# Will this change to a Trainium2 kernel pass its check?

The kernel runs 3 model parts in a row (beit, dsv2, gptneo) on the 8 cores of one Trainium2 chip. It is written with Tile and Bass and kept as a source tree under src/, which a build step joins into one file. The check builds it, runs it in the instruction-level simulator with the race detector on, and compares the outputs with a reference. The source before the change passes.

## The change

~~~diff
--- a/src/beit/attention.py
+++ b/src/beit/attention.py
@@ -26,6 +26,6 @@
     nc.tensor.wait_ge(s.dve, at[2])
     nc.tensor.wait_ge(s.act, at[1])
     at, left = attend(nc, arena, c, s, at, [512] * 8, scores, t.p, t.small[:, 8:40], (3, 7),
-                      lambda n: t.pt[:, n // 4, :, n % 4 * 128:n % 4 * 128 + 128], (0, 2, 4, 6), {0: (5, (2, 3)), 1: (8, (6, 7))}, mix, leave)
+                      lambda n: t.pt[:, n // 4, :, n % 4 * 128:n % 4 * 128 + 128], (0, 1, 2, 4, 5, 6), {0: (5, (2, 3)), 1: (8, (6, 7))}, mix, leave)
     return at
 
--- a/src/beit/loads.py
+++ b/src/beit/loads.py
@@ -11,5 +11,9 @@
     for name, w, key in (("wq", t.wq, "w_q"), ("wk", t.wk, "w_k"), ("wv", t.wv, "w_v"), ("wo", t.wo, "w_o"),
                          ("wup", t.wup, "w_up"), ("wdn", t.wdn, "w_down")):
         out["beit." + name] = (w[:], tiles(ins["beit_" + key][:, :]))
+    out |= {"beit.bob": (t.bob[:], ins["beit_b_o"][:].partition_broadcast(64)),
+            "beit.lsa": (t.lsa[:], ins["beit_ls_a"][:].partition_broadcast(64))}
     return out
+def own_rows(t, ins, pid):
+    return {"beit.xown": (t.xown[:], ins["beit_x"][bass.ds(pid * 64, 64), :])}
 
--- a/src/beit/norm_in.py
+++ b/src/beit/norm_in.py
@@ -1,8 +1,8 @@
 from concourse import mybir
-from src.common import consts
 from src.common.consts import first_column
 from src.common.order import NUMBER
 from src.common.sems import RING
+from src.common.warm import warm
 ALU = mybir.AluOpType
 ACT = mybir.ActivationFunctionType
 ON_ACT = (2, 3, 6, 7)
@@ -35,20 +35,16 @@
             turn = nc.tensor.transpose(out, t.h[:, i, k * 128:(k + 1) * 128], c.eye[:])
             if i == 3 and k % 2:
                 turn.then_inc(s.pe, 1)
-        if i == 2:
-            consts.turn_columns(nc, arena, c, s, "a", 7)
-    nc.vector.wait_ge(s.pe, 1)
-    consts.keep_columns(nc, arena, c, s, "a", 7)
-    nc.scalar.wait_ge(s.dve, 10)
-    nc.vector.wait_ge(s.dve, 10)
+        if i < 3:
+            warm(nc, arena, c, 6, 4)
     for k in range(8):
         src = arena.bank16(k // 2)[:, (k % 2) * 512:(k % 2 + 1) * 512]
         gain, bias = c.cols_a[:, g + k:g + k + 1], c.cols_a[:, b + k:b + k + 1]
         if k in ON_ACT:
-            nc.scalar.wait_ge(s.pe, 2 + k // 2)
+            nc.scalar.wait_ge(s.pe, 1 + k // 2)
             nc.scalar.activation(t.hT[:, k, :], src, ACT.Identity, bias=bias, scale=gain).then_inc(s.act, 1)
         else:
-            nc.vector.wait_ge(s.pe, 2 + k // 2)
+            nc.vector.wait_ge(s.pe, 1 + k // 2)
             nc.vector.tensor_scalar(t.hT[:, k, :], src, gain, bias, ALU.mult, ALU.add).then_inc(s.dve, 1)
-    return 5, 15, 14, 3
+    return 4, 15, 13, 3
 
--- a/src/beit/out_proj.py
+++ b/src/beit/out_proj.py
@@ -1,18 +1,13 @@
-import concourse.bass as bass
 from concourse import mybir
 from src.common.consts import first_column
 from src.common.order import NUMBER
 from src.common.sems import RING
 ALU = mybir.AluOpType
 ACT = mybir.ActivationFunctionType
-def load(nc, t, ins):
-    pid = nc.gpsimd.partition_id()
-    nc.gpsimd.dma_start(t.bob[:], ins["beit_b_o"][:].partition_broadcast(64))
-    nc.gpsimd.dma_start(t.lsa[:], ins["beit_ls_a"][:].partition_broadcast(64))
-    nc.gpsimd.dma_start(t.xown[:], ins["beit_x"][bass.ds(pid * 64, 64), :])
-    return pid
 def residual(nc, c, t, s):
     bd, ls = first_column("beit_b_down"), first_column("beit_ls_m")
+    for load in (NUMBER["beit.xown"], NUMBER["beit.bob"], NUMBER["beit.lsa"]):
+        nc.gpsimd.wait_ge(s.ring[load % RING], 16 * (load // RING + 1))
     nc.gpsimd.tensor_tensor(t.xres[:], t.bob[:], t.lsa[:], ALU.mult).then_inc(s.pool, 1)
     nc.gpsimd.wait_ge(s.pool, 1)
     nc.gpsimd.tensor_tensor(t.xres[:], t.xres[:], t.xown[:], ALU.add).then_inc(s.pool, 1)
--- a/src/beit/qkv.py
+++ b/src/beit/qkv.py
@@ -1,7 +1,7 @@
 from concourse import mybir
 from src.beit import config
 from src.beit.norm_in import ON_ACT
-from src.common.consts import first_column, keep_columns, turn_columns
+from src.common.consts import first_column
 from src.common.order import NUMBER
 from src.common.sems import RING
 ALU = mybir.AluOpType
@@ -35,8 +35,5 @@
     mm.then_inc(s.pe, 1)
     nc.scalar.wait_ge(s.pe, pe + 3)
     nc.scalar.copy(t.v[:, :, :], arena.bank(6).rearrange("p (r e) -> p r e", r=4)).then_inc(s.act, 1)
-    turn_columns(nc, arena, c, s, "b", 7)
-    nc.vector.wait_ge(s.pe, pe + 4)
-    keep_columns(nc, arena, c, s, "b", 7)
-    return pe + 4, act + 2, dve + 2, pool
+    return pe + 3, act + 2, dve + 1, pool
 
--- a/src/beit/stages.py
+++ b/src/beit/stages.py
@@ -1,31 +1,38 @@
 from src.beit import attention as mix
-from src.beit import finish, mlp, norm_in, out_proj, qkv
+from src.beit import finish, loads, mlp, norm_in, out_proj, qkv
 from src.common import consts
 from src.common.exchange import EVERY, gather, scatter
 from src.common.sems import settle
+from src.common.warm import warm
+from src.dsv2 import loads as dsv2_loads
 from src.dsv2 import weights
 def flat(x):
     return x[:].rearrange("p r k c -> p r (k c)")
 def start(k):
-    nc, c, t = k.nc, k.c, k.b
-    nc.scalar.preload_act_table_set("natural_log_exp_and_others")
-    consts.load_columns(nc, c, k.ins, "a", nc.scalar)
+    nc, c, s, t = k.nc, k.c, k.s, k.b
     done = {}
     with k.tc.tile_critical(name="loads_in", done=done):
         k.load(done, "beit.x0", "beit.hank1", [t.x, t.wq, t.wk, t.wv, t.hank])
-    consts.load_columns(nc, c, k.ins, "b", nc.sync)
+    consts.build(nc, c)
+    done = {}
+    with k.tc.tile_critical(name="columns", done=done):
+        nc.scalar.preload_act_table_set("natural_log_exp_and_others")
+        consts.load_columns(nc, c, s, k.ins)
+        at = consts.turn_columns(nc, k.arena, c, s)
+        done[(s.dve, at[2])] = [c.cols_a[:], c.cols_b[:]]
+        at = weights.diagonals(nc, c, k.d, s, at)
+        warm(nc, k.arena, c, 5, 12)
+        settle(done, s, at, [c.rows_a, c.rows_b, c.eye, c.ones, k.d.diag, *[k.arena.banks[i] for i in (5, 6, 7)]])
+    pid = nc.sync.partition_id()
+    k.loads |= loads.own_rows(t, k.ins, pid) | dsv2_loads.own_rows(k.d, k.ins, pid)
     done = {}
     with k.tc.tile_critical(name="loads_out", done=done):
-        k.load(done, "beit.wo", "dsv2.wkvr1", [t.wo, k.d.wqr, k.d.wkvr])
-    consts.build(nc, c)
+        k.load(done, "beit.xown", "dsv2.gates", [t.xown, t.bob, t.lsa, t.wo, k.d.wqr, k.d.wkvr, k.d.cs, k.d.kcs, k.d.gates])
 def residual(k):
-    nc, tc, c, s, t = k.nc, k.tc, k.c, k.s, k.b
-    pid = out_proj.load(nc, t, k.ins)
-    done = {}
-    with tc.tile_critical(name="beit_res", done=done):
-        at = out_proj.residual(nc, c, t, s)
+    c, s, t, done = k.c, k.s, k.b, {}
+    with k.tc.tile_critical(name="beit_res", done=done):
+        at = out_proj.residual(k.nc, c, t, s)
         settle(done, s, at, [t.xres, t.bob, t.lsa, t.xown, t.bls, c.cols_a])
-    return pid
 def attention(k):
     nc, tc, arena, c, s, t = k.nc, k.tc, k.arena, k.c, k.s, k.b
     done = {}
@@ -34,7 +41,7 @@
         at = qkv.run(nc, arena, c, t, s, at)
         at = mix.run(nc, arena, c, t, s, at)
         settle(done, s, at, [t.x, t.h, t.hT, t.stats, t.aggr, t.small, t.wq, t.wk, t.wv, t.qT, t.kT, t.v, t.p, t.pt, t.mixT, t.hank,
-                             c.eye, c.flip, c.rows_a, c.rows_b, c.cols_a, c.cols_b, c.eps6, *arena.banks])
+                             c.eye, c.flip, c.ones, c.cols_a, c.eps6, *arena.banks])
 def feed_forward(k):
     nc, tc, arena, c, s, t = k.nc, k.tc, k.arena, k.c, k.s, k.b
     land = [t.mixr, t.hall0, t.hall1, t.yall0, t.yall1, t.yall2, t.yall3]
@@ -43,7 +50,8 @@
         done = {}
         with tc.tile_critical(name="beit_out", done=done):
             nc.sync.wait_ge(s.pe, 1)
-            k.load(done, "dsv2.wkvr2", "beit.wup", [k.d.wkvr, t.wup])
+            k.load(done, "dsv2.wkvr2", "beit.wdn", [k.d.wkvr, t.wup, t.wdn])
+            warm(nc, arena, c, 4, 8)
             at = out_proj.project(nc, arena, t, s)
             at = weights.fold_query(nc, arena, c, k.d, s, at, range(4))
             at = out_proj.norm(nc, arena, c, t, s, at)
@@ -51,7 +59,7 @@
             done[(s.dve, at[2])] = [t.hs1[:]]
             at = out_proj.turn_residual(nc, arena, c, t, s, at)
             settle(done, s, at, [t.mixr, t.wo, t.lsa, t.xres, t.x1, t.stats, t.aggr, t.small, t.hn, t.x1bT, t.bls, k.d.diag, k.d.wqr, k.d.wqc,
-                                 c.eye, c.eye32, c.cols_a, c.eps6, *arena.banks])
+                                 c.eye, c.eye32, c.ones, c.cols_a, c.eps6, *arena.banks])
         for p in range(2):
             gather(cc, 1 + p, flat((t.hall0, t.hall1)[p]), (t.hs0, t.hs1)[p][:].rearrange("p k c -> p (k c)"))
         done = {}
@@ -64,7 +72,7 @@
         done = {}
         with tc.tile_critical(name="beit_mlp", done=done):
             nc.sync.wait_ge(s.pe, 1)
-            k.load(done, "beit.wdn", "dsv2.wo", [t.wdn, k.d.lift, k.d.wo])
+            k.load(done, "dsv2.lift", "dsv2.wg0", [k.d.lift, k.d.wo, k.d.wg])
             at = mlp.up(nc, arena, c, t, s)
             done[(s.pe, at[0])] = [t.wup[:], t.hall0[:], t.hall1[:]]
             at = mlp.down(nc, arena, t, s, at)
@@ -73,19 +81,20 @@
             settle(done, s, at, [t.wdn, t.hid, c.cols_a, *arena.banks])
         for p in range(4):
             scatter(cc, 3 + p, flat((t.yall0, t.yall1, t.yall2, t.yall3)[p]), flat((t.ysrc0, t.ysrc1, t.ysrc2, t.ysrc3)[p]))
-        nc.scalar.preload_act_table_set("natural_log_exp_and_others")
         done = {}
         with tc.tile_critical(name="beit_end", done=done):
+            nc.scalar.preload_act_table_set("natural_log_exp_and_others")
             at = finish.run(nc, arena, c, t, s)
             done[(s.dve, at[2] - 1)] = [t.h00[:]]
             settle(done, s, at, [t.yall0, t.yall1, t.yall2, t.yall3, t.y0T, t.x1bT, t.sq, t.rinv, t.h01, c.eye, c.ones, c.cols_a, c.eps6,
                                  *[arena.banks[i] for i in (1, 2, 4, 5, 6)]])
+def rows(k):
+    t, s, done = k.b, k.s, {}
+    with k.tc.tile_critical(name="beit_rows", done=done):
+        at = finish.natural(k.nc, k.arena, k.c, t, s)
+        settle(done, s, at, [t.y0T, t.y0, k.c.eye, k.arena.banks[3]])
 def output(k, cc, n):
-    nc, t, s = k.nc, k.b, k.s
-    done = {}
-    with k.tc.tile_critical(name="beit_rows", done=done):
-        at = finish.natural(nc, k.arena, k.c, t, s)
-        settle(done, s, at, [t.y0T, t.y0, k.c.eye, k.arena.banks[3]])
+    nc, t = k.nc, k.b
     gather(cc, n, k.rows0[:, :], t.y0[:], "R p c -> S (R p) c")
     nc.sync.dma_start(k.outs[0][:, :], k.rows0[:, :])
 
--- a/src/common/consts.py
+++ b/src/common/consts.py
@@ -40,17 +40,18 @@
     g.memset(c.eps5[:], 1e-5)
     g.memset(c.mask[:], 0.0)
     g.affine_select(c.mask[:], c.mask[:], [[-1, P]], ALU.is_ge, MASKED, base=0, channel_multiplier=1)
-def load_columns(nc, c, ins, group, engine):
-    rows, at = (c.rows_a if group == "a" else c.rows_b), 0
-    for key, n in COLUMNS[group]:
-        engine.dma_start(rows[at:at + n, :], ins[key][:].rearrange("(k p) -> k p", p=P))
-        at += n
-def turn_columns(nc, arena, c, s, group, bank):
-    n = sum(n for _, n in COLUMNS[group])
-    rows = c.rows_a if group == "a" else c.rows_b
-    nc.tensor.transpose(arena.bank16(bank)[:, 0:n], rows[0:n, :], c.eye[0:n, 0:n]).then_inc(s.pe, 1)
-def keep_columns(nc, arena, c, s, group, bank):
-    n = sum(n for _, n in COLUMNS[group])
-    cols = c.cols_a if group == "a" else c.cols_b
-    nc.vector.tensor_copy(cols[:, 0:n], arena.bank16(bank)[:, 0:n]).then_inc(s.dve, 1)
+def load_columns(nc, c, s, ins):
+    for group, rows, sem in (("a", c.rows_a, s.cols_a), ("b", c.rows_b, s.cols_b)):
+        at = 0
+        for key, n in COLUMNS[group]:
+            nc.scalar.dma_start(rows[at:at + n, :], ins[key][:].rearrange("(k p) -> k p", p=P)).then_inc(sem, 16)
+            at += n
+def turn_columns(nc, arena, c, s):
+    for i, (group, rows, cols, sem, bank) in enumerate((("a", c.rows_a, c.cols_a, s.cols_a, 7), ("b", c.rows_b, c.cols_b, s.cols_b, 6))):
+        n, out = sum(n for _, n in COLUMNS[group]), arena.bank16(bank)
+        nc.tensor.wait_ge(sem, 16 * len(COLUMNS[group]))
+        nc.tensor.transpose(out[:, 0:n], rows[0:n, :], c.eye[0:n, 0:n]).then_inc(s.pe, 1)
+        nc.vector.wait_ge(s.pe, i + 1)
+        nc.vector.tensor_copy(cols[:, 0:n], out[:, 0:n]).then_inc(s.dve, 1)
+    return 2, 0, 2, 0
 
--- a/src/common/order.py
+++ b/src/common/order.py
@@ -1,11 +1,12 @@
 ORDER = (
     "beit.x0", "beit.x1", "beit.x2", "beit.x3", "beit.wq", "beit.wk", "beit.wv", "beit.hank0", "beit.hank1",
-    "beit.wo", "dsv2.wqr", "dsv2.wkvr0", "dsv2.wkvr1",
-    "dsv2.wkvr2", "dsv2.wkvr3", "beit.wup",
-    "beit.wdn", "dsv2.lift", "dsv2.wo",
-    "gptneo.k0", "gptneo.k1", "dsv2.wg0", "dsv2.wu0",
+    "beit.xown", "beit.bob", "beit.lsa", "beit.wo", "dsv2.wqr", "dsv2.wkvr0", "dsv2.wkvr1",
+    "dsv2.cs0", "dsv2.cs1", "dsv2.cs2", "dsv2.cs3", "dsv2.kcs0", "dsv2.kcs1", "dsv2.kcs2", "dsv2.kcs3", "dsv2.gates",
+    "dsv2.wkvr2", "dsv2.wkvr3", "beit.wup", "beit.wdn",
+    "dsv2.lift", "dsv2.wo", "dsv2.wg0",
+    "gptneo.k0", "gptneo.k1", "dsv2.wu0",
     "dsv2.wg1", "dsv2.sg1", "dsv2.wu1", "dsv2.su1", "dsv2.wd0", "dsv2.wd1", "dsv2.wd2", "dsv2.wd3",
-    "gptneo.wq", "gptneo.wk", "gptneo.wv", "gptneo.v0", "gptneo.v1", "gptneo.wo",
+    "gptneo.wq", "gptneo.wk", "gptneo.wv", "gptneo.v0", "gptneo.v1", "gptneo.wo", "gptneo.bo",
 )
 NUMBER = {name: n for n, name in enumerate(ORDER)}
 
--- a/src/common/sems.py
+++ b/src/common/sems.py
@@ -2,6 +2,7 @@
 class Sems:
     def __init__(self, tc):
         self.pe, self.act, self.dve, self.pool, self.sp = (tc.alloc_semaphore(n) for n in ("pe", "act", "dve", "pool", "sp"))
+        self.cols_a, self.cols_b = tc.alloc_semaphore("cols_a"), tc.alloc_semaphore("cols_b")
         self.ring = [tc.alloc_semaphore(f"ring{i}") for i in range(RING)]
 def settle(done, s, at, tensors):
     for sem, value in zip((s.pe, s.act, s.dve, s.pool), at):
--- /dev/null
+++ b/src/common/warm.py
@@ -0,0 +1,4 @@
+def warm(nc, arena, c, bank, n):
+    for _ in range(n):
+        nc.tensor.matmul(arena.bank(bank), c.ones[:], c.eye[:].unsqueeze(1).broadcast_to([128, 4, 128]), start=True, stop=True)
+
--- a/src/dsv2/loads.py
+++ b/src/dsv2/loads.py
@@ -1,3 +1,4 @@
+import concourse.bass as bass
 from src.dsv2.config import SPLIT
 def tiles(ap):
     return ap.rearrange("(k p) n -> p k n", p=128)
@@ -18,5 +19,12 @@
     out["dsv2.wd1"] = (t.wd[0:64, 5, :], down[0, 640:704, :])
     out["dsv2.wd2"] = (t.wd[64:128, 5, :], shared[0:64, :])
     out["dsv2.wd3"] = (t.wd[0:112, 6, :], shared[64:176, :])
+    for q in range(4):
+        table = ins["dsv2_cos" if q < 2 else "dsv2_sin"]
+        out[f"dsv2.cs{q}"] = (t.cs[:, :, q * 32:(q + 1) * 32], table[:, :].rearrange("(i p) c -> p i c", p=128))
+    out["dsv2.gates"] = (t.gates[:, 0, :], ins["dsv2_gates"][:, 0].partition_broadcast(128))
     return out
+def own_rows(t, ins, pid):
+    own = bass.ds((pid * 64 + 256) % 384, 64)
+    return {f"dsv2.kcs{q}": (t.kcs[:, q * 32:(q + 1) * 32], ins["dsv2_cos" if q < 2 else "dsv2_sin"][own, :]) for q in range(4)}
 
--- a/src/dsv2/stages.py
+++ b/src/dsv2/stages.py
@@ -2,16 +2,12 @@
 from src.beit import stages as beit
 from src.common.exchange import EVERY, gather, scatter
 from src.common.sems import settle
+from src.common.warm import warm
 from src.dsv2 import attention as mix
 from src.dsv2 import config, down as out_sums, experts as hidden, finish as total, latents, lift, out_proj, query, weights
 from src.gptneo import stages as gptneo
 def start(k):
     nc, c, s, t = k.nc, k.c, k.s, k.d
-    weights.load_tables(nc, t, k.ins)
-    done = {}
-    with k.tc.tile_critical(name="dsv2_diag", done=done):
-        at = weights.diagonals(nc, c, t, s)
-        settle(done, s, at, [t.diag, c.eye, c.cols_b])
     done = {}
     with k.tc.tile_critical(name="dsv2_tables", done=done):
         at = weights.tables(nc, k.arena, c, t, s, config.SCALE)
@@ -19,50 +15,54 @@
 def attention(k):
     nc, tc, arena, c, s, t, b = k.nc, k.tc, k.arena, k.c, k.s, k.d, k.b
     land = [t.hT0, t.hT1, t.resid, t.lat, t.mix0, t.mix1]
-    with tc.collective(replica_groups=EVERY, shared_outs=[x[:] for x in land] + [k.rows0[:, :]], sems=7) as cc:
+    with tc.collective(replica_groups=EVERY, shared_outs=[x[:] for x in land], sems=6) as cc:
         for n, (dst, src) in enumerate(((t.hT0, b.h00), (t.hT1, b.h01))):
             gather(cc, n, beit.flat(dst), src[:].rearrange("p k c -> p (k c)"))
         scatter(cc, 2, beit.flat(t.resid), b.y0T[:].rearrange("p d (s k) c -> p (d s) (k c)", k=2))
         done = {}
         with tc.tile_critical(name="dsv2_entry", done=done):
             at = latents.project(nc, arena, c, t, s, (b.h00, b.h01))
+            warm(nc, arena, c, 6, 6)
             query.first_half(nc, arena, t)
             at = latents.turn(nc, arena, c, t, s, at)
             done[(s.dve, at[2])] = [t.lsrc[:]]
             at = query.second_half(nc, arena, t, s, at)
             settle(done, s, at, [b.h00, b.h01, t.wkvc, t.wqc, t.latn, t.ktmp, t.krot, t.kcs, t.small, t.hT0, t.hT1, t.qn, t.qr, t.qtab,
-                                 c.eye, c.cols_b, c.eps6, *[arena.banks[i] for i in (0, 1, 2, 3, 4, 5, 7)]])
+                                 c.eye, c.ones, c.cols_b, c.eps6, *arena.banks])
         gather(cc, 3, beit.flat(t.lat), t.lsrc[:].rearrange("p k c -> p (k c)"))
-        beit.output(k, cc, 6)
+        beit.rows(k)
         done = {}
         with tc.tile_critical(name="dsv2_mix", done=done):
             nc.sync.wait_ge(s.pe, 1)
-            k.load(done, "gptneo.k0", "dsv2.wu0", [k.g.kp, t.wg, t.wu])
+            k.load(done, "gptneo.k0", "dsv2.wu0", [k.g.kp, t.wu])
+            warm(nc, arena, c, 0, 10)
             at = lift.run(nc, arena, t, s)
             at, first = mix.run(nc, arena, c, t, s, at)
             done[(s.act, first)] = [t.mixs0[:]]
             settle(done, s, at, [t.lat, t.latv, t.lift, t.kn, t.v, t.qn, t.qr, t.p, t.pt, t.small, t.mixs1, t.resid, t.residg,
-                                 c.eye, c.mask, c.cols_b, *arena.banks])
+                                 c.eye, c.ones, c.mask, c.cols_b, *arena.banks])
         for h, (dst, src) in enumerate(((t.mix0, t.mixs0), (t.mix1, t.mixs1))):
             gather(cc, 4 + h, dst[:], src[:])
 def experts(k):
     nc, tc, arena, c, s, t = k.nc, k.tc, k.arena, k.c, k.s, k.d
-    with tc.collective(replica_groups=EVERY, shared_outs=[x[:] for x in (t.xg0, t.xg1, t.ssall, t.x2all)], sems=4) as cc:
+    with tc.collective(replica_groups=EVERY, shared_outs=[x[:] for x in (t.xg0, t.xg1, t.ssall, t.x2all)] + [k.rows0[:, :]], sems=5) as cc:
         done = {}
         with tc.tile_critical(name="dsv2_out", done=done):
+            warm(nc, arena, c, 3, 14)
             at = out_proj.run(nc, arena, c, t, s)
             done.update({(s.dve, 1): [t.xgs0[:]], (s.dve, 4): [t.xgs1[:]], (s.dve, 5): [t.x2T[:]]})
-            settle(done, s, at, [t.wo, t.mix0, t.mix1, t.resid, t.residg, t.x2T, t.sq, t.ssrow, c.ones, c.cols_b,
-                                 *[arena.banks[i] for i in (0, 1, 2)]])
+            settle(done, s, at, [t.wo, t.mix0, t.mix1, t.resid, t.residg, t.x2T, t.sq, t.ssrow, c.ones, c.eye, c.cols_b,
+                                 *[arena.banks[i] for i in (0, 1, 2, 3)]])
         gather(cc, 0, t.xg0[:], t.xgs0[:])
         gather(cc, 1, t.xg1[:], t.xgs1[:])
         gather(cc, 2, t.ssall[:], t.ssrow[:], "R p c -> S (R p) c")
         gather(cc, 3, t.x2all[:], t.x2T[:, :, 368:384], "R p m c -> S p R m c")
+        beit.output(k, cc, 4)
     gptneo.keys(k)
     done = {}
     with tc.tile_critical(name="dsv2_up", done=done):
         nc.sync.wait_ge(s.pe, 1)
-        k.load(done, "dsv2.wg1", "gptneo.wo", [t.wg, t.wu, t.wd, k.g.wq, k.g.wk, k.g.wv, k.g.vp, k.g.wo])
+        k.load(done, "dsv2.wg1", "gptneo.bo", [t.wg, t.wu, t.wd, k.g.wq, k.g.wk, k.g.wv, k.g.vp, k.g.wo, k.g.bo])
         at = hidden.up(nc, arena, c, t, s)
         settle(done, s, at, [t.xg0, t.xg1, t.wg, t.wu, t.ssall, t.rst, t.rstg, t.gates, t.t1, t.t2, t.sil, t.hid, c.ones32, c.eps6,
                              *[arena.banks[i] for i in range(5)]])
@@ -79,20 +79,22 @@
         at = out_sums.last_tokens(nc, arena, t, s)
         settle(done, s, at, [t.hid, t.wd, t.y16s, *[arena.banks[i] for i in (4, 5, 6, 7)]])
     gather(cc, 0, t.y16all[:], t.y16s[:], "R p c -> S (R p) c")
-def down(k, cc, m):
+def down(k, m, receivers):
     nc, arena, s, t = k.nc, k.arena, k.s, k.d
     done = {}
     with k.tc.tile_critical(name=f"dsv2_down{m}", done=done):
-        at = out_sums.piece(nc, arena, t, s, m, range(8))
+        at = out_sums.piece(nc, arena, t, s, m, receivers)
         settle(done, s, at, [t.hid, t.wd, (t.ysrc0, t.ysrc1)[m], *[arena.banks[i] for i in range(4)]])
+def spread(k, cc, m):
+    t = k.d
     scatter(cc, 1 + m, (t.yall0, t.yall1)[m][:], (t.ysrc0, t.ysrc1)[m][:])
-def finish(k, cc):
+def finish(k, m):
     nc, arena, s, t = k.nc, k.arena, k.s, k.d
-    for m in range(2):
-        done = {}
-        with k.tc.tile_critical(name=f"dsv2_end{m}", done=done):
-            at = total.run(nc, arena, k.c, t, s, m)
-            settle(done, s, at, [(t.yall0, t.yall1)[m], t.x2T, t.y1T, t.y1n, k.c.eye, arena.banks[4 + m], arena.banks[6 + m]])
-    gather(cc, 3, k.rows1[:, :].rearrange("(a p) c -> p a c", p=128), t.y1n[:], "R p a c -> S p a (R c)")
-    nc.sync.dma_start(k.outs[1][:, :], k.rows1[:, :])
+    done = {}
+    with k.tc.tile_critical(name=f"dsv2_end{m}", done=done):
+        at = total.run(nc, arena, k.c, t, s, m)
+        settle(done, s, at, [(t.yall0, t.yall1)[m], t.x2T, t.y1T, t.y1n, k.c.eye, arena.banks[4 + m], arena.banks[6 + m]])
+def output(k, cc):
+    gather(cc, 3, k.rows1[:, :].rearrange("(a p) c -> p a c", p=128), k.d.y1n[:], "R p a c -> S p a (R c)")
+    k.nc.sync.dma_start(k.outs[1][:, :], k.rows1[:, :])
 
--- a/src/dsv2/weights.py
+++ b/src/dsv2/weights.py
@@ -1,24 +1,17 @@
-import concourse.bass as bass
 from concourse import mybir
 from src.common.consts import first_column
 from src.common.order import NUMBER
 from src.common.sems import RING
 ALU = mybir.AluOpType
 ACT = mybir.ActivationFunctionType
-def load_tables(nc, t, ins):
-    pid = nc.sync.partition_id()
-    own = bass.ds((pid * 64 + 256) % 384, 64)
-    for q in range(4):
-        src = ins["dsv2_cos" if q < 2 else "dsv2_sin"]
-        nc.sync.dma_start(t.cs[:, :, q * 32:(q + 1) * 32], src[:, :].rearrange("(i p) c -> p i c", p=128))
-        nc.sync.dma_start(t.kcs[:, q * 32:(q + 1) * 32], src[own, :])
-    nc.sync.dma_start(t.gates[:, 0, :], ins["dsv2_gates"][:, 0].partition_broadcast(128))
-def diagonals(nc, c, t, s):
+def diagonals(nc, c, t, s, at):
+    pe, act, dve, pool = at
     g = first_column("dsv2_g_a")
+    nc.vector.wait_ge(s.dve, dve)
     for k in range(16):
-        d = nc.gpsimd.tensor_scalar(t.diag[:, k, :], c.eye[:], c.cols_b[:, g + k:g + k + 1], None, ALU.mult)
-    d.then_inc(s.pool, 1)
-    return 0, 0, 0, 1
+        d = nc.vector.tensor_scalar(t.diag[:, k, :], c.eye[:], c.cols_b[:, g + k:g + k + 1], None, ALU.mult)
+    d.then_inc(s.dve, 1)
+    return pe, act, dve + 1, pool
 def fold_query(nc, arena, c, t, s, at, tiles):
     pe, act, dve, pool = at
     load = NUMBER["dsv2.wqr"]
@@ -57,6 +50,9 @@
     nc.gpsimd.tensor_copy(w[:, :, :, 224:256], w[:, :, :, 128:160]).then_inc(s.pool, 1)
     return pe, act, dve, pool + 1
 def tables(nc, arena, c, t, s, scale):
+    for name in ("cs0", "cs1", "cs2", "cs3", "kcs0", "kcs1", "kcs2", "kcs3", "gates"):
+        load = NUMBER["dsv2." + name]
+        nc.gpsimd.wait_ge(s.ring[load % RING], 16 * (load // RING + 1))
     nc.gpsimd.tensor_scalar(t.cs[:, :, 64:96], t.cs[:, :, 64:96], -1.0, None, ALU.mult).then_inc(s.pool, 1)
     nc.gpsimd.tensor_scalar(t.kcs[:, 64:96], t.kcs[:, 64:96], -1.0, None, ALU.mult)
     nc.gpsimd.tensor_copy(t.gates[0:64, 1, :], t.gates[0:64, 0, :]).then_inc(s.pool, 1)
--- a/src/gptneo/loads.py
+++ b/src/gptneo/loads.py
@@ -7,5 +7,6 @@
             out[f"gptneo.{name}{h}"] = (w[:, h, :, :], ins[key][:, h, :, :].rearrange("b s e -> s b e"))
     for name, w in (("wq", t.wq), ("wk", t.wk), ("wv", t.wv), ("wo", t.wo)):
         out["gptneo." + name] = (w[:], tiles(ins["gptneo_w_" + name[1]][:, :]))
+    out["gptneo.bo"] = (t.bo[:], ins["gptneo_b_o"][:].partition_broadcast(16))
     return out
 
--- a/src/gptneo/out_proj.py
+++ b/src/gptneo/out_proj.py
@@ -15,6 +15,8 @@
         for m in range(2 if k == 0 else 0):
             nc.tensor.matmul(out[:, m * 128:(m + 1) * 128], t.xr[:, m, :], c.eye[:], start=False, stop=False)
     mm.then_inc(s.pe, 1)
+    load = NUMBER["gptneo.bo"]
+    nc.vector.wait_ge(s.ring[load % RING], 16 * (load // RING + 1))
     nc.vector.wait_ge(s.pe, 1)
     nc.vector.tensor_tensor(t.o[:], out, t.bo[:], ALU.add).then_inc(s.dve, 1)
     return 1, 0, 1, 0
--- a/src/gptneo/stages.py
+++ b/src/gptneo/stages.py
@@ -14,28 +14,33 @@
     with k.tc.tile_critical(name="gptneo_keys", done=done):
         at = weights.turn_keys(nc, arena, c, t, s)
         settle(done, s, at, [t.kp, c.eye, arena.banks[5], arena.banks[6]])
-def projections(k, pid):
+def normed(k):
     nc, tc, arena, c, s, t = k.nc, k.tc, k.arena, k.c, k.s, k.g
-    nc.gpsimd.dma_start(t.bo[:], k.ins["gptneo_b_o"][:].partition_broadcast(16))
     done = {}
     with tc.tile_critical(name="gptneo_norm", done=done):
+        nc.scalar.preload_act_table_set("natural_log_exp_and_others")
         at = norm.gathered(nc, arena, t, k.d, s)
         at = norm.run(nc, arena, c, t, s, at)
         settle(done, s, at, [k.d.y16all, k.d.x2all, t.sel, t.xT, t.sums, t.cen, t.sq, t.hT, c.ones32, c.cols_b, c.eps5,
                              *[arena.banks[i] for i in (4, 5, 6)]])
     done = {}
     with tc.tile_critical(name="gptneo_own", done=done):
-        at = out_proj.own_residual(nc, t, s, pid)
+        at = out_proj.own_residual(nc, t, s, k.pid)
         settle(done, s, at, [t.xT, t.xr])
+def projections(k):
+    nc, tc, arena, s, t = k.nc, k.tc, k.arena, k.s, k.g
+    done = {}
+    with tc.tile_critical(name="gptneo_qkv", done=done):
+        at = qkv.run(nc, arena, t, s)
+        settle(done, s, at, [t.wq, t.wk, t.wv, t.hT, t.qf, t.qb, t.prod, t.vn, *[arena.banks[i] for i in (4, 5, 6)]])
 def attention(k, cc):
     nc, tc, arena, c, s, t = k.nc, k.tc, k.arena, k.c, k.s, k.g
     done = {}
     with tc.tile_critical(name="gptneo_mix", done=done):
-        at = qkv.run(nc, arena, t, s)
-        at = mix.scores(nc, arena, c, t, s, at)
+        at = mix.scores(nc, arena, c, t, s, (0, 0, 0, 0))
         at = mix.softmax(nc, arena, c, t, s, at)
         at = mix.mix(nc, arena, c, t, s, at)
-        settle(done, s, at, [t.wq, t.wk, t.wv, t.hT, t.qf, t.qb, t.prod, t.vn, t.kp, t.vp, t.sT, t.small, t.p, t.diag, t.pT, t.mix,
+        settle(done, s, at, [t.qb, t.prod, t.vn, t.kp, t.vp, t.sT, t.small, t.p, t.diag, t.pT, t.mix,
                              c.eye, c.eye32, c.ones32, *[arena.banks[i] for i in (4, 5, 6, 7)]])
     gather(cc, 4, t.mixall[:], t.mix[:])
 def output(k, cc):
--- a/src/schedule.py
+++ b/src/schedule.py
@@ -16,6 +16,7 @@
         self.arena = Arena(tc.nc)
         self.c = Names(self.arena, consts.TABLE)
         self.s = Sems(tc)
+        self.pid = tc.nc.gpsimd.partition_id()
         self.b = Names(self.arena, beit_plan.TABLE)
         self.d = Names(self.arena, dsv2_plan.TABLE)
         self.g = Names(self.arena, gptneo_plan.TABLE)
@@ -29,7 +30,7 @@
     k = Kernel(tc, ins, outs)
     beit.start(k)
     beit.attention(k)
-    pid = beit.residual(k)
+    beit.residual(k)
     dsv2.start(k)
     gptneo.start(k)
     beit.feed_forward(k)
@@ -37,10 +38,16 @@
     dsv2.experts(k)
     with dsv2.sums(k) as cc:
         dsv2.last_tokens(k, cc)
-        dsv2.down(k, cc, 0)
-        gptneo.projections(k, pid)
-        dsv2.down(k, cc, 1)
+        dsv2.down(k, 0, range(8))
+        dsv2.spread(k, cc, 0)
+        gptneo.normed(k)
+        dsv2.down(k, 1, range(4))
+        gptneo.projections(k)
+        dsv2.finish(k, 0)
+        dsv2.down(k, 1, range(4, 8))
+        dsv2.spread(k, cc, 1)
         gptneo.attention(k, cc)
-        dsv2.finish(k, cc)
+        dsv2.finish(k, 1)
+        dsv2.output(k, cc)
         gptneo.output(k, cc)
 
~~~

## Review

The diff adds names such as beit.xown, dsv2.cs0 and gptneo.bo to ORDER in src/common/order.py and passes them to k.load, while new waits use s.ring[load % RING]. The Kernel class lies around the hunk of src/schedule.py at line 16. Question: how does Kernel.load issue a range of loads, when is k.loads built, and which engine and semaphores does it use?

~~~text
$ cat -n src/schedule.py | sed -n '1,60p'
1	from src.beit import stages as beit
2	from src.common import consts, stream
3	from src.common.arena import BF16, Arena, Names
4	from src.common.sems import Sems
5	from src.dsv2 import stages as dsv2
6	from src.dsv2 import loads as dsv2_loads
7	from src.dsv2 import plan as dsv2_plan
8	from src.beit import loads as beit_loads
9	from src.beit import plan as beit_plan
10	from src.gptneo import loads as gptneo_loads
11	from src.gptneo import plan as gptneo_plan
12	from src.gptneo import stages as gptneo
13	class Kernel:
14	    def __init__(self, tc, ins, outs):
15	        self.tc, self.nc, self.ins, self.outs = tc, tc.nc, ins, outs
16	        self.arena = Arena(tc.nc)
17	        self.c = Names(self.arena, consts.TABLE)
18	        self.s = Sems(tc)
19	        self.b = Names(self.arena, beit_plan.TABLE)
20	        self.d = Names(self.arena, dsv2_plan.TABLE)
21	        self.g = Names(self.arena, gptneo_plan.TABLE)
22	        self.rows0 = tc.nc.dram_tensor("y0_rows", [512, 1024], BF16)
23	        self.rows1 = tc.nc.dram_tensor("y1_rows", [384, 2048], BF16)
24	        self.loads = beit_loads.loads(self.b, ins) | dsv2_loads.loads(self.d, ins) | gptneo_loads.loads(self.g, ins)
25	    def load(self, done, first, last, tensors):
26	        stream.issue(self.nc, self.s, self.loads, first, last)
27	        done[(self.s.sp, 1)] = [x[:] for x in tensors]
28	def run(tc, ins, outs):
29	    k = Kernel(tc, ins, outs)
30	    beit.start(k)
31	    beit.attention(k)
32	    pid = beit.residual(k)
33	    dsv2.start(k)
34	    gptneo.start(k)
35	    beit.feed_forward(k)
36	    dsv2.attention(k)
37	    dsv2.experts(k)
38	    with dsv2.sums(k) as cc:
39	        dsv2.last_tokens(k, cc)
40	        dsv2.down(k, cc, 0)
41	        gptneo.projections(k, pid)
42	        dsv2.down(k, cc, 1)
43	        gptneo.attention(k, cc)
44	        dsv2.finish(k, cc)
45	        gptneo.output(k, cc)
~~~

Lines 25-27 showed that Kernel.load calls stream.issue and puts the tiles under (s.sp, 1) in done; k.loads is merged on line 24; those lines did not show the engine or the ring semaphores. The import on line 2 points to src/common/stream.py. Question: how does stream.issue use ring slots, which engine issues, and what does it wait for before a slot is used again?

~~~text
$ cat -n src/common/stream.py | sed -n '1,40p'
1	from src.common.order import NUMBER, ORDER
2	from src.common.sems import RING
3	def issue(nc, s, loads, first, last):
4	    for n in range(NUMBER[first], NUMBER[last] + 1):
5	        dst, src = loads[ORDER[n]]
6	        if n >= RING:
7	            nc.sync.wait_ge(s.ring[n % RING], 16 * (n // RING))
8	        nc.sync.dma_start(dst, src).then_inc(s.ring[n % RING], 16)
9	    nc.sync.nop().then_inc(s.sp, 1)
~~~

stream.issue issues on nc.sync, waits for the slot's previous round when n is at least RING, and increments s.sp once after the last issue, not after arrival. The diff adds a wait with NUMBER and RING to src/gptneo/out_proj.py without touching its imports. Question: does this file already import both names, and what do its semaphores and bo access look like around the hunk?

~~~text
$ cat -n src/gptneo/out_proj.py | sed -n '1,30p'
1	import concourse.bass as bass
2	from concourse import mybir
3	from src.common.order import NUMBER
4	from src.common.sems import RING
5	ALU = mybir.AluOpType
6	def own_residual(nc, t, s, pid):
7	    nc.gpsimd.tensor_copy(t.xr[:], t.xT[:, bass.ds(pid * 2, 2), :]).then_inc(s.pool, 1)
8	    return 0, 0, 0, 1
9	def run(nc, arena, c, t, s):
10	    out = arena.bank(5, 256, rows=16)
11	    load = NUMBER["gptneo.wo"]
12	    nc.tensor.wait_ge(s.ring[load % RING], 16 * (load // RING + 1))
13	    for k in range(16):
14	        mm = nc.tensor.matmul(out, t.mixall[:, k // 2, (k % 2) * 16:(k % 2) * 16 + 16], t.wo[:, k, :], start=k == 0, stop=k == 15)
15	        for m in range(2 if k == 0 else 0):
16	            nc.tensor.matmul(out[:, m * 128:(m + 1) * 128], t.xr[:, m, :], c.eye[:], start=False, stop=False)
17	    mm.then_inc(s.pe, 1)
18	    nc.vector.wait_ge(s.pe, 1)
19	    nc.vector.tensor_tensor(t.o[:], out, t.bo[:], ALU.add).then_inc(s.dve, 1)
20	    return 1, 0, 1, 0
~~~

Lines 3-4 of src/gptneo/out_proj.py import both names, so the new wait on gptneo.bo resolves there. Hazards named: early loads of wdn, wg, bo, cs, gates and bob, and early diag, may land on live bytes; ring counts; the 6-part attend call; PSUM banks. Question: where do the plan tables place the tiles wdn, wg, bo, cs, kcs, gates, diag, xown, bob, lsa, and what is RING?

~~~text
$ grep -rnE '^RING|plan\.py|^\s*\(?"(wdn|wup|wg|wu|bo|cs|kcs|gates|diag|xown|bob|lsa|lift|wo|rows_a|rows_b|wkvr|x|h|hT|y0|y0T|p|pt|hall0|mixr|eye|ones|cols_a)"' src
src/common/sems.py:1:RING = 24
src/beit/loads.py:12:                         ("wup", t.wup, "w_up"), ("wdn", t.wdn, "w_down")):
~~~

The pattern showed RING = 24 in src/common/sems.py line 1 but no placement line, so the tables have another form; where the tiles lie is still open. Question: what form do the TABLE entries in the dsv2 plan take, and where do cs, kcs, gates, diag, wg, wo and lift lie there? src/schedule.py line 7 names this module.

~~~text
$ grep -rnE . src/dsv2/plan.py
1:from src.common.arena import BF16, F32
2:TABLE = {
3:    "dsv2.wqr": ("raw", 0, [128, 16, 384], BF16),
4:    "dsv2.wkvr": ("raw", 12288, [128, 16, 576], BF16),
5:    "dsv2.wqc": ("attn", 0, [128, 8, 512], BF16),
6:    "dsv2.wkvc": ("attn", 8192, [128, 8, 576], BF16),
7:    "dsv2.lift": ("attn", 17408, [128, 4, 512], BF16),
8:    "dsv2.wo": ("attn", 21504, [128, 16, 256], BF16),
9:    "dsv2.wg": ("gate", 0, [128, 16, 880], BF16),
10:    "dsv2.wu": ("up", 0, [128, 16, 880], BF16),
11:    "dsv2.wd": ("down", 0, [128, 7, 2048], BF16),
12:    "dsv2.diag": ("act", 2048, [128, 16, 128], BF16),
13:    "dsv2.qtab": ("const", 3200, [128, 384], F32),
14:    "dsv2.cs": ("const", 4736, [128, 3, 128], BF16),
15:    "dsv2.kcs": ("const", 5504, [64, 128], BF16),
16:    "dsv2.gates": ("const", 5760, [128, 2, 384], BF16),
17:    "dsv2.lsrc": ("const", 7296, [128, 5, 64], BF16),
18:    "dsv2.latn": ("const", 7936, [64, 512], BF16),
19:    "dsv2.krot": ("const", 8960, [64, 2, 64], BF16),
20:    "dsv2.ktmp": ("const", 9216, [64, 2, 64], F32),
21:    "dsv2.small": ("const", 9728, [128, 64], F32),
22:    "dsv2.hT0": ("early", 0, [128, 8, 4, 64], BF16),
23:    "dsv2.hT1": ("early", 4096, [128, 8, 4, 64], BF16),
24:    "dsv2.lat": ("early", 8192, [128, 8, 5, 64], BF16),
25:    "dsv2.mix0": ("early", 13312, [128, 8, 384], BF16),
26:    "dsv2.mix1": ("early", 19456, [128, 8, 384], BF16),
27:    "dsv2.resid": ("early", 25600, [128, 8, 2, 64], BF16),
28:    "dsv2.qn": ("early", 27648, [128, 2, 384], BF16),
29:    "dsv2.qr": ("early", 29184, [128, 2, 384], BF16),
30:    "dsv2.kn": ("early", 30720, [128, 2, 384], BF16),
31:    "dsv2.v": ("early", 32256, [128, 3, 256], BF16),
32:    "dsv2.pt": ("early", 33792, [128, 2, 3, 384], BF16),
33:    "dsv2.p": ("early", 38400, [128, 3, 384], BF16),
34:    "dsv2.latv": ("act", 2048, [128, 4, 384], BF16),
35:    "dsv2.mixs0": ("act", 5120, [128, 384], BF16),
36:    "dsv2.mixs1": ("act", 5888, [128, 384], BF16),
37:    "dsv2.x2T": ("raw", 24576, [128, 2, 384], F32),
38:    "dsv2.residg": ("act", 6656, [128, 2, 384], BF16),
39:    "dsv2.xgs0": ("act", 8192, [128, 384], BF16),
40:    "dsv2.xgs1": ("act", 8960, [128, 384], BF16),
(61 lines in all)
~~~

Tiles lie in regions at byte offsets: dsv2.diag takes act 2048 to 6144 (16*128*2 bytes), dsv2.cs const from 4736, dsv2.gates const 5760 to 7296, dsv2.wg gate 0 to 28160. diag and wg now get filled earlier. src/schedule.py line 9 names the beit plan. Question: which beit tiles share act, gate, const or raw bytes, and where do wdn, bob, lsa, xown lie?

~~~text
$ cat -n src/beit/plan.py | sed -n '1,75p'
1	from src.common.arena import BF16, F32
2	TABLE = {
3	    "beit.wq": ("early", 0, [128, 8, 128], BF16),
4	    "beit.wk": ("early", 2048, [128, 8, 128], BF16),
5	    "beit.wv": ("early", 4096, [128, 8, 128], BF16),
6	    "beit.wo": ("early", 6144, [128, 8, 1024], BF16),
7	    "beit.wup": ("early", 22528, [128, 8, 512], BF16),
8	    "beit.wdn": ("early", 30720, [128, 4, 1024], BF16),
9	    "beit.hank": ("early", 38912, [128, 2, 896], BF16),
10	    "beit.x": ("down", 0, [128, 4, 1024], BF16),
11	    "beit.h": ("down", 8192, [128, 4, 1024], BF16),
12	    "beit.hT": ("down", 16384, [128, 8, 512], BF16),
13	    "beit.qT": ("down", 24576, [128, 512], BF16),
14	    "beit.kT": ("down", 25600, [128, 512], BF16),
15	    "beit.v": ("down", 26624, [128, 4, 128], BF16),
16	    "beit.mixT": ("down", 27648, [128, 512], BF16),
17	    "beit.pt": ("down", 8192, [128, 2, 4, 512], BF16),
18	    "beit.p": ("gate", 0, [128, 3, 512], BF16),
19	    "beit.x1": ("down", 16384, [64, 1024], F32),
20	    "beit.hn": ("down", 20480, [64, 1024], BF16),
21	    "beit.bob": ("up", 0, [64, 1024], BF16),
22	    "beit.xown": ("up", 2048, [64, 1024], BF16),
23	    "beit.lsa": ("up", 4096, [64, 1024], BF16),
24	    "beit.xres": ("up", 6144, [64, 1024], F32),
25	    "beit.hs0": ("act", 8192, [128, 4, 64], BF16),
26	    "beit.hs1": ("act", 8704, [128, 4, 64], BF16),
27	    "beit.x1bT": ("act", 9216, [128, 8, 64], F32),
28	    "beit.hall0": ("up", 10240, [128, 8, 4, 64], BF16),
29	    "beit.hall1": ("up", 14336, [128, 8, 4, 64], BF16),
30	    "beit.yall0": ("up", 18432, [128, 8, 2, 64], BF16),
31	    "beit.yall1": ("up", 20480, [128, 8, 2, 64], BF16),
32	    "beit.yall2": ("up", 22528, [128, 8, 2, 64], BF16),
33	    "beit.yall3": ("up", 24576, [128, 8, 2, 64], BF16),
34	    "beit.mixr": ("up", 26624, [128, 8, 64], BF16),
35	    "beit.ysrc0": ("down", 8192, [128, 8, 2, 64], BF16),
36	    "beit.ysrc1": ("down", 10240, [128, 8, 2, 64], BF16),
37	    "beit.ysrc2": ("down", 12288, [128, 8, 2, 64], BF16),
38	    "beit.ysrc3": ("down", 14336, [128, 8, 2, 64], BF16),
39	    "beit.hid": ("down", 24576, [128, 4, 512], BF16),
40	    "beit.y0T": ("act", 11264, [128, 2, 8, 64], BF16),
41	    "beit.h00": ("act", 8192, [128, 4, 64], BF16),
42	    "beit.h01": ("act", 8704, [128, 4, 64], BF16),
43	    "beit.y0": ("act", 0, [64, 1024], BF16),
44	    "beit.sq": ("act", 6656, [128, 512], BF16),
45	    "beit.rinv": ("act", 13312, [128, 64], F32),
46	    "beit.stats": ("act", 13568, [128, 4, 2, 6], F32),
47	    "beit.aggr": ("act", 13760, [128, 4, 2], F32),
48	    "beit.small": ("act", 13824, [128, 64], F32),
49	    "beit.bls": ("act", 14080, [128, 8], F32),
50	}
~~~

beit.wdn lies at early 30720 to 38912 with beit.hank directly after it; bob, xown and lsa fill up 0 to 6144; in act, beit.stats starts at 13568, clear of diag; beit.p overlaps wg in gate. Question: where in const do rows_a, rows_b, ones, eye and the columns lie against dsv2.cs at 4736, and when does consts.build write ones and eye? The diff's consts hunk points here.

~~~text
$ cat -n src/common/consts.py | sed -n '1,45p'
1	from concourse import mybir
2	from src.common.arena import BF16, F32, P
3	ALU = mybir.AluOpType
4	MASKED = -(2.0 ** 100)
5	TABLE = {
6	    "const.eye": ("const", 0, [P, P], BF16),
7	    "const.flip": ("const", 256, [P, P], BF16),
8	    "const.ones": ("const", 512, [P, P], BF16),
9	    "const.mask": ("const", 768, [P, P], BF16),
10	    "const.eye32": ("const", 1024, [P, P], F32),
11	    "const.ones32": ("const", 1536, [P, P], F32),
12	    "const.rows_a": ("const", 2048, [P, P], BF16),
13	    "const.rows_b": ("const", 2304, [P, P], BF16),
14	    "const.cols_a": ("const", 2560, [P, 64], F32),
15	    "const.cols_b": ("const", 2816, [P, 64], F32),
16	    "const.eps6": ("const", 3072, [P, 1], F32),
17	    "const.eps5": ("const", 3104, [P, 1], F32),
18	}
19	COLUMNS = {
20	    "a": [("beit_g_a", 8), ("beit_b_a", 8), ("beit_b_q", 1), ("beit_b_k", 1), ("beit_b_v", 1), ("beit_g_m", 8),
21	          ("beit_b_m", 8), ("beit_b_up", 4), ("beit_b_down", 8), ("beit_ls_m", 8)],
22	    "b": [("dsv2_g_a", 16), ("dsv2_g_c", 4), ("dsv2_g_m", 2), ("gptneo_g_a", 16), ("gptneo_b_a", 16)],
23	}
24	def first_column(name):
25	    for group in COLUMNS.values():
26	        at = 0
27	        for key, n in group:
28	            if key == name:
29	                return at
30	            at += n
31	    raise KeyError(name)
32	def build(nc, c):
33	    g = nc.gpsimd
34	    g.memset(c.ones[:], 1.0)
35	    g.memset(c.ones32[:], 1.0)
36	    g.affine_select(c.eye[:], c.ones[:], [[-1, P]], ALU.is_equal, 0.0, base=0, channel_multiplier=1)
37	    g.affine_select(c.flip[:], c.ones[:], [[1, P]], ALU.is_equal, 0.0, base=1 - P, channel_multiplier=1)
38	    g.affine_select(c.eye32[:], c.ones32[:], [[-1, P]], ALU.is_equal, 0.0, base=0, channel_multiplier=1)
39	    g.memset(c.eps6[:], 1e-6)
40	    g.memset(c.eps5[:], 1e-5)
41	    g.memset(c.mask[:], 0.0)
42	    g.affine_select(c.mask[:], c.mask[:], [[-1, P]], ALU.is_ge, MASKED, base=0, channel_multiplier=1)
43	def load_columns(nc, c, ins, group, engine):
44	    rows, at = (c.rows_a if group == "a" else c.rows_b), 0
45	    for key, n in COLUMNS[group]:
~~~

const tiles end at eps5, 3104, so rows_a and rows_b (2048 to 2560) clear cs at 4736; consts.build writes eye and ones on gpsimd. Moved lifetimes remain open: beit.y0 (act 0 to 2048) must now live past dsv2_out, gptneo.bo loads at dsv2_up, y1n precedes gptneo_mix. Question: which later dsv2 and gptneo tiles overlap those bytes?

~~~text
$ grep -rnE '"gptneo\.[a-zA-Z0-9]+": \(|"dsv2\.(sq|ssrow|ssall|x2all|xg[01]|y1T|y1n|y16[a-z]+|yall[01]|ysrc[01])": \(' src
src/gptneo/plan.py:3:    "gptneo.wq": ("raw", 0, [128, 16, 256], BF16),
src/gptneo/plan.py:4:    "gptneo.wk": ("raw", 8192, [128, 16, 256], BF16),
src/gptneo/plan.py:5:    "gptneo.wv": ("raw", 16384, [128, 16, 256], BF16),
src/gptneo/plan.py:6:    "gptneo.kp": ("attn", 0, [128, 2, 16, 128], BF16),
src/gptneo/plan.py:7:    "gptneo.vp": ("attn", 8192, [128, 2, 16, 128], BF16),
src/gptneo/plan.py:8:    "gptneo.wo": ("attn", 16384, [128, 16, 256], BF16),
src/gptneo/plan.py:9:    "gptneo.bo": ("attn", 24576, [16, 256], BF16),
src/gptneo/plan.py:10:    "gptneo.sel": ("const", 9984, [128, 16], BF16),
src/gptneo/plan.py:11:    "gptneo.oall": ("gate", 16384, [16, 8, 256], BF16),
src/gptneo/plan.py:12:    "gptneo.mixall": ("gate", 20480, [128, 8, 32], BF16),
src/gptneo/plan.py:13:    "gptneo.xT": ("up", 0, [128, 16, 16], BF16),
src/gptneo/plan.py:14:    "gptneo.cen": ("up", 512, [128, 16, 16], F32),
src/gptneo/plan.py:15:    "gptneo.sq": ("up", 1536, [128, 16, 16], F32),
src/gptneo/plan.py:16:    "gptneo.hT": ("up", 2560, [128, 16, 16], BF16),
src/gptneo/plan.py:17:    "gptneo.sums": ("up", 3072, [128, 4, 16], F32),
src/gptneo/plan.py:18:    "gptneo.qf": ("up", 3328, [128, 32], F32),
src/gptneo/plan.py:19:    "gptneo.qb": ("up", 3456, [128, 32], BF16),
src/gptneo/plan.py:20:    "gptneo.vn": ("up", 3520, [128, 32], F32),
src/gptneo/plan.py:21:    "gptneo.prod": ("up", 3648, [128, 32], F32),
src/gptneo/plan.py:22:    "gptneo.sT": ("up", 3776, [128, 32], F32),
src/gptneo/plan.py:23:    "gptneo.pT": ("up", 3904, [128, 32], BF16),
src/gptneo/plan.py:24:    "gptneo.mix": ("up", 3968, [128, 32], BF16),
src/gptneo/plan.py:25:    "gptneo.small": ("up", 4032, [32, 16], F32),
src/gptneo/plan.py:26:    "gptneo.diag": ("up", 4096, [32, 32], F32),
src/gptneo/plan.py:27:    "gptneo.p": ("up", 4224, [32, 128], BF16),
src/gptneo/plan.py:28:    "gptneo.o": ("up", 4480, [16, 256], BF16),
src/gptneo/plan.py:29:    "gptneo.xr": ("up", 4992, [128, 2, 16], BF16),
src/dsv2/plan.py:41:    "dsv2.sq": ("act", 9728, [128, 2, 384], BF16),
src/dsv2/plan.py:42:    "dsv2.ssrow": ("act", 11264, [1, 384], F32),
src/dsv2/plan.py:43:    "dsv2.xg0": ("early", 0, [128, 8, 384], BF16),
src/dsv2/plan.py:44:    "dsv2.xg1": ("early", 6144, [128, 8, 384], BF16),
src/dsv2/plan.py:45:    "dsv2.x2all": ("early", 12288, [128, 8, 2, 16], F32),
src/dsv2/plan.py:46:    "dsv2.ssall": ("early", 40960, [8, 384], F32),
src/dsv2/plan.py:53:    "dsv2.ysrc0": ("early", 13312, [128, 8, 384], BF16),
src/dsv2/plan.py:54:    "dsv2.ysrc1": ("early", 19456, [128, 8, 384], BF16),
src/dsv2/plan.py:55:    "dsv2.yall0": ("gate", 0, [128, 8, 384], BF16),
src/dsv2/plan.py:56:    "dsv2.yall1": ("gate", 6144, [128, 8, 384], BF16),
src/dsv2/plan.py:57:    "dsv2.y16all": ("gate", 12288, [128, 2048], BF16),
src/dsv2/plan.py:58:    "dsv2.y16s": ("gate", 20992, [16, 2048], BF16),
src/dsv2/plan.py:59:    "dsv2.y1T": ("gate", 25088, [128, 2, 384], BF16),
(41 lines in all)
~~~

act below 2048 holds none of the printed later tiles; sq and ssrow start at 9728 and 11264, though dsv2 plan lines 47 to 52 stay unread. bo (attn 24576) overlaps dsv2.wo, read before dsv2_up. The attend hunk widens a tuple to six entries. Question: which engine does that tuple pick, and are its counts derived from it?

~~~text
$ grep -rnE 'def (attend|bank|bank16)|from .*attend|wait_ge|then_inc\(s\.(pe|act|dve|pool)|for (n|j|i|q|r|x) in|if n|else|left|(act|dve|pool|pe)[a-z_]* = ' src/common
src/common/arena.py:21:        self.banks = [nc.alloc_psum_tensor(f"bank{i}", [P, 512], F32) for i in range(8)]
src/common/arena.py:24:        size = (2 if dtype == BF16 else 4)
src/common/arena.py:25:        for n in shape[1:]:
src/common/arena.py:29:    def bank(self, i, cols=512, rows=P):
src/common/arena.py:31:    def bank16(self, i):
src/common/stream.py:4:    for n in range(NUMBER[first], NUMBER[last] + 1):
src/common/stream.py:6:        if n >= RING:
src/common/stream.py:7:            nc.sync.wait_ge(s.ring[n % RING], 16 * (n // RING))
src/common/consts.py:44:    rows, at = (c.rows_a if group == "a" else c.rows_b), 0
src/common/consts.py:50:    rows = c.rows_a if group == "a" else c.rows_b
src/common/consts.py:51:    nc.tensor.transpose(arena.bank16(bank)[:, 0:n], rows[0:n, :], c.eye[0:n, 0:n]).then_inc(s.pe, 1)
src/common/consts.py:54:    cols = c.cols_a if group == "a" else c.cols_b
src/common/consts.py:55:    nc.vector.tensor_copy(cols[:, 0:n], arena.bank16(bank)[:, 0:n]).then_inc(s.dve, 1)
src/common/sems.py:4:        self.pe, self.act, self.dve, self.pool, self.sp = (tc.alloc_semaphore(n) for n in ("pe", "act", "dve", "pool", "sp"))
src/common/sems.py:5:        self.ring = [tc.alloc_semaphore(f"ring{i}") for i in range(RING)]
src/common/sems.py:9:            done.setdefault((sem, value), []).extend(x[:] for x in tensors)
src/common/softmax.py:5:def attend(nc, arena, c, s, at, widths, scores, p, m, turned, dst, on_act, after, mix, leave):
src/common/softmax.py:6:    pe, act, dve, pool = at
src/common/softmax.py:8:    of_scores, of_exp, evac, left, due = {}, {}, {}, {}, []
src/common/softmax.py:9:    for n in range(3):
src/common/softmax.py:13:    for n in range(-1, count + 1):
src/common/softmax.py:14:        if n + 1 < count:
src/common/softmax.py:16:            nc.vector.wait_ge(s.pe, of_scores[n + 1])
src/common/softmax.py:17:            nc.vector.tensor_reduce(m[:, k:k + 1], sb, AX.X, ALU.max, negate=True).then_inc(s.dve, 1)
src/common/softmax.py:19:            nc.scalar.wait_ge(s.dve, dve)
src/common/softmax.py:20:            nc.scalar.activation(pn, sb, ACT.Exp, bias=m[:, k:k + 1], scale=1.0, accum_out=m[:, k + 1:k + 2]).then_inc(s.act, 1)
src/common/softmax.py:25:            nc.vector.wait_ge(s.act, of_exp[n])
src/common/softmax.py:26:            nc.vector.reciprocal(m[:, k + 2:k + 3], m[:, k + 1:k + 2]).then_inc(s.dve, 1)
src/common/softmax.py:27:            nc.vector.wait_ge(s.dve, dve + 1)
src/common/softmax.py:28:            nc.vector.tensor_scalar(pn, pn, m[:, k + 2:k + 3], None, ALU.mult).then_inc(s.dve, 1)
src/common/softmax.py:30:            nc.tensor.wait_ge(s.dve, dve)
src/common/softmax.py:31:            if n >= 2:
src/common/softmax.py:32:                nc.tensor.wait_ge(*evac[n - 2])
src/common/softmax.py:34:            for r in range(w // 128):
src/common/softmax.py:36:            turn.then_inc(s.pe, 1)
src/common/softmax.py:39:            if n + 3 < count:
src/common/softmax.py:44:            nc.scalar.wait_ge(s.pe, ready)
src/common/softmax.py:47:            left[h] = act
src/common/softmax.py:49:        if n >= 1:
src/common/softmax.py:52:            if n - 1 in on_act:
(53 lines in all)
~~~

In softmax.py, attend's tuple is on_act, and line 52 chooses by n - 1 in on_act; the derivation of evac counts was not shown. Names from the hunks remain: the new ring waits for cs, kcs and gates are on gpsimd, gptneo_mix drops qf and starts at zero counts, piece gets half the receivers in down 1. Question: which engines read these tiles, and which lines use receivers?

~~~text
$ grep -rnE 'nc\.[a-z]+\..*t\.(kcs|cs|gates|qf|qb|prod|vn|lsa|xown|bob)\[|receivers|def (piece|tables|scores)|"dsv2\.(y1n|hid|t1|t2|sil|rst|rstg)"' src
src/gptneo/attention.py:7:def scores(nc, arena, c, t, s, at):
src/gptneo/attention.py:12:        mm = nc.tensor.matmul(sT[:, n:n + 1], t.kp[:, n // 16, n % 16, :], t.qb[:, n:n + 1], start=True, stop=True)
src/gptneo/attention.py:14:    nc.tensor.matmul(new, t.prod[:], c.ones32[:, 0:1], start=True, stop=True).then_inc(s.pe, 1)
src/gptneo/attention.py:59:    nc.vector.tensor_tensor(t.vn[:], share, t.vn[:], ALU.mult).then_inc(s.dve, 1)
src/gptneo/attention.py:62:    nc.vector.tensor_tensor(t.mix[:], out, t.vn[:], ALU.add).then_inc(s.dve, 1)
src/gptneo/qkv.py:17:    nc.vector.tensor_scalar(t.qf[:], arena.bank(BANKS[0], 32), SCALE, None, ALU.mult).then_inc(s.dve, 1)
src/gptneo/qkv.py:19:    nc.vector.tensor_copy(t.qb[:], t.qf[:]).then_inc(s.dve, 1)
src/gptneo/qkv.py:21:    nc.vector.tensor_tensor(t.prod[:], arena.bank(BANKS[1], 32), t.qf[:], ALU.mult).then_inc(s.dve, 1)
src/gptneo/qkv.py:23:    nc.scalar.copy(t.vn[:], arena.bank(BANKS[2], 32)).then_inc(s.act, 1)
src/beit/attention.py:11:    def scores(n):
src/beit/out_proj.py:10:    nc.gpsimd.dma_start(t.bob[:], ins["beit_b_o"][:].partition_broadcast(64))
src/beit/out_proj.py:11:    nc.gpsimd.dma_start(t.lsa[:], ins["beit_ls_a"][:].partition_broadcast(64))
src/beit/out_proj.py:12:    nc.gpsimd.dma_start(t.xown[:], ins["beit_x"][bass.ds(pid * 64, 64), :])
src/beit/out_proj.py:16:    nc.gpsimd.tensor_tensor(t.xres[:], t.bob[:], t.lsa[:], ALU.mult).then_inc(s.pool, 1)
src/beit/out_proj.py:18:    nc.gpsimd.tensor_tensor(t.xres[:], t.xres[:], t.xown[:], ALU.add).then_inc(s.pool, 1)
src/beit/out_proj.py:30:        nc.vector.tensor_tensor(t.x1[:, cols], out, t.lsa[:, cols], ALU.mult).then_inc(s.dve, 1)
src/dsv2/down.py:20:def piece(nc, arena, t, s, m, receivers):
src/dsv2/down.py:22:    for i, r in enumerate(receivers):
src/dsv2/down.py:34:    n = len(receivers)
src/dsv2/experts.py:25:        nc.vector.tensor_tensor(t.rstg[:, i, :], t.rst[:], t.gates[:, i, :], ALU.mult).then_inc(s.dve, 1)
src/dsv2/latents.py:19:    nc.vector.tensor_tensor(t.ktmp[:, 0, :], rot, t.kcs[:, 0:64], ALU.mult)
src/dsv2/latents.py:20:    nc.vector.tensor_tensor(t.ktmp[:, 1, 0:32], rot[:, 32:64], t.kcs[:, 64:96], ALU.mult)
src/dsv2/latents.py:21:    nc.vector.tensor_tensor(t.ktmp[:, 1, 32:64], rot[:, 0:32], t.kcs[:, 96:128], ALU.mult).then_inc(s.dve, 1)
src/dsv2/plan.py:47:    "dsv2.rst": ("early", 27648, [128, 384], F32),
src/dsv2/plan.py:48:    "dsv2.rstg": ("early", 29184, [128, 2, 384], F32),
src/dsv2/plan.py:49:    "dsv2.t1": ("early", 32256, [128, 2, 384], F32),
src/dsv2/plan.py:50:    "dsv2.t2": ("early", 35328, [128, 2, 384], F32),
src/dsv2/plan.py:51:    "dsv2.sil": ("early", 38400, [128, 2, 384], BF16),
src/dsv2/plan.py:52:    "dsv2.hid": ("act", 0, [128, 7, 384], BF16),
src/dsv2/plan.py:60:    "dsv2.y1n": ("gate", 26624, [128, 3, 256], BF16),
src/dsv2/attention.py:11:    def scores(n):
src/dsv2/weights.py:13:        nc.sync.dma_start(t.cs[:, :, q * 32:(q + 1) * 32], src[:, :].rearrange("(i p) c -> p i c", p=128))
src/dsv2/weights.py:14:        nc.sync.dma_start(t.kcs[:, q * 32:(q + 1) * 32], src[own, :])
src/dsv2/weights.py:15:    nc.sync.dma_start(t.gates[:, 0, :], ins["dsv2_gates"][:, 0].partition_broadcast(128))
src/dsv2/weights.py:59:def tables(nc, arena, c, t, s, scale):
src/dsv2/weights.py:60:    nc.gpsimd.tensor_scalar(t.cs[:, :, 64:96], t.cs[:, :, 64:96], -1.0, None, ALU.mult).then_inc(s.pool, 1)
src/dsv2/weights.py:61:    nc.gpsimd.tensor_scalar(t.kcs[:, 64:96], t.kcs[:, 64:96], -1.0, None, ALU.mult)
src/dsv2/weights.py:62:    nc.gpsimd.tensor_copy(t.gates[0:64, 1, :], t.gates[0:64, 0, :]).then_inc(s.pool, 1)
src/dsv2/weights.py:63:    nc.vector.memset(t.gates[64:128, 1, :], 1.0)
src/dsv2/weights.py:67:        turn = nc.tensor.transpose(out[:, i * 128:(i + 1) * 128], t.cs[:, i, :], c.eye[:])
~~~

Piece enumerates receivers (down.py 22); hid shares act 0 with y0 but belongs to dsv2_up, later than the gather; y1n takes gate 26624 upward, clear of mixall. Still open: attend's evac waits, the PE wait ahead of transposing t.cs (weights.py 67), and qkv counts after norm_in loses one DVE increment. Question: what do these lines count from?

~~~text
$ grep -rnE 'ON_ACT|evac|due|wait_ge\(s\.pool, 1\)|(act|dve|pe) - |def run\(nc, arena, c, t, s, at\)|wait_ge\(s\.(act|dve), (1[0-9]|[5-9])' src
src/gptneo/norm.py:15:def run(nc, arena, c, t, s, at):
src/gptneo/attention.py:48:    nc.tensor.wait_ge(s.dve, dve - 2)
src/common/softmax.py:8:    of_scores, of_exp, evac, left, due = {}, {}, {}, {}, []
src/common/softmax.py:32:                nc.tensor.wait_ge(*evac[n - 2])
src/common/softmax.py:43:        for h, ready in due:
src/common/softmax.py:48:        due = []
src/common/softmax.py:56:                evac[n - 1] = (s.act, act)
src/common/softmax.py:61:                evac[n - 1] = (s.dve, dve)
src/common/softmax.py:67:                    nc.tensor.wait_ge(*evac[i])
src/common/softmax.py:70:                due.append((h, pe))
src/common/softmax.py:71:    for h, ready in due:
src/beit/norm_in.py:8:ON_ACT = (2, 3, 6, 7)
src/beit/norm_in.py:30:            nc.vector.wait_ge(s.act, 11)
src/beit/norm_in.py:32:            nc.tensor.wait_ge(s.dve, 9)
src/beit/norm_in.py:42:    nc.scalar.wait_ge(s.dve, 10)
src/beit/norm_in.py:43:    nc.vector.wait_ge(s.dve, 10)
src/beit/norm_in.py:47:        if k in ON_ACT:
src/beit/mlp.py:32:                nc.tensor.wait_ge(s.act, act - 3 + k)
src/beit/finish.py:25:    nc.gpsimd.wait_ge(s.dve, 7)
src/beit/attention.py:7:def run(nc, arena, c, t, s, at):
src/beit/out_proj.py:17:    nc.gpsimd.wait_ge(s.pool, 1)
src/beit/qkv.py:3:from src.beit.norm_in import ON_ACT
src/beit/qkv.py:14:def run(nc, arena, c, t, s, at):
src/beit/qkv.py:20:        on_act = sum(j in ON_ACT for j in range(k + 1))
src/beit/qkv.py:21:        nc.tensor.wait_ge(s.act, act - 4 + on_act)
src/beit/qkv.py:22:        nc.tensor.wait_ge(s.dve, dve - 4 + k + 1 - on_act)
src/dsv2/latents.py:34:    nc.tensor.wait_ge(s.pool, 1)
src/dsv2/attention.py:10:def run(nc, arena, c, t, s, at):
src/dsv2/weights.py:65:    nc.tensor.wait_ge(s.pool, 1)
~~~

Evac entries take the running act or dve count (softmax.py 56, 61) and are waited at line 67; weights.py 65 makes PE wait for pool 1 before transposing t.cs; qkv.py 21-22 count back from the values handed over. Left open is the split of down 1 into receivers 0-3 and 4-7. Question: do piece's banks, waits and returned counts follow i or r?

~~~text
$ cat -n src/dsv2/down.py | sed -n '1,45p'
1	from src.common.order import NUMBER
2	from src.common.sems import RING
3	from src.dsv2.config import HID_TILES
4	def last_tokens(nc, arena, t, s):
5	    for kk, n in enumerate(HID_TILES):
6	        for part in {0: ("wd0",), 5: ("wd1", "wd2"), 6: ("wd3",)}.get(kk, ()):
7	            load = NUMBER["dsv2." + part]
8	            nc.tensor.wait_ge(s.ring[load % RING], 16 * (load // RING + 1))
9	        for q in range(4):
10	            mm = nc.tensor.matmul(arena.bank(4 + q, rows=16), t.hid[0:n, kk, 368:384], t.wd[0:n, kk, q * 512:(q + 1) * 512],
11	                                  start=kk == 0, stop=kk == 6)
12	            if kk == 6:
13	                mm.then_inc(s.pe, 1)
14	    for q in range(4):
15	        engine = (nc.vector, nc.scalar)[q % 2]
16	        engine.wait_ge(s.pe, q + 1)
17	        copy = nc.scalar.copy if q % 2 else nc.vector.tensor_copy
18	        copy(t.y16s[:, q * 512:(q + 1) * 512], arena.bank(4 + q, rows=16)).then_inc((s.dve, s.act)[q % 2], 1)
19	    return 4, 2, 2, 0
20	def piece(nc, arena, t, s, m, receivers):
21	    ysrc = (t.ysrc0, t.ysrc1)[m]
22	    for i, r in enumerate(receivers):
23	        out = arena.bank(i % 4, 384)
24	        if i >= 4:
25	            nc.tensor.wait_ge((s.dve, s.act)[i % 2], i // 2 - 1)
26	        at = (2 * r + m) * 128
27	        for kk, n in enumerate(HID_TILES):
28	            mm = nc.tensor.matmul(out, t.wd[0:n, kk, at:at + 128], t.hid[0:n, kk, :], start=kk == 0, stop=kk == 6)
29	        mm.then_inc(s.pe, 1)
30	        engine = (nc.vector, nc.scalar)[i % 2]
31	        engine.wait_ge(s.pe, i + 1)
32	        copy = nc.scalar.copy if i % 2 else nc.vector.tensor_copy
33	        copy(ysrc[:, r, :], out).then_inc((s.dve, s.act)[i % 2], 1)
34	    n = len(receivers)
35	    return n, n // 2, (n + 1) // 2, 0
~~~

The down.py lines answer the question: banks and waits follow i, the position in receivers, and the returned counts follow its length, while r picks only the weight columns and the ysrc row; either half of four never enters the branch at line 24, so it skips the wait at line 25. No printed line makes a named hazard fire. Question for the run: does the changed kernel pass, given that the trailing warm matmuls and the middle of attend were not read in full?

## Verdict

1. The change moves loads earlier onto the sync ring, turns the columns before beit attention, adds warm matmuls, splits down 1 and moves the y0 gather.
2. Ring: ranges stay contiguous; stream.py 6-8 waits for the slot's earlier round. gptneo.bo is load 49, slot 1, value 48, and out_proj.py 3-4 already imports NUMBER and RING.
3. Former Tile-tracked loads of bob, lsa, xown, cs, kcs and gates now rely on gpsimd ring waits. Pool increments follow them; PE waits for pool 1 (weights.py 65) before reading cs.
4. Memory: diag (act 2048-6144) clears beit.stats (13568); wdn ends at hank's start, 38912; bo overlaps dsv2.wo, which dsv2_out settles before dsv2_up; y0 shares act 0 with hid, which dsv2_up settles after the gather; wg follows beit.p in order.
5. Counts: norm_in loses one PE and one DVE increment and returns 4 and 13; qkv.py 21-22 counts back from the ACT and DVE values handed over. softmax.py 56, 61 and 67 derive the evac waits, and tile 3 stays on DVE.
6. Greatest risk: piece on receivers 4-7 waiting for missing increments. down.py 24-25 tests i, so with four receivers that PE wait is never reached.
7. Open, low weight: warm in columns follows the last PE increment on bank 5; PE likely writes that bank next, in order. Tile's handling of overlapping tiles was not read. The kernel likely passes.

Forecast: passes.

## The check

~~~text
tile_stack_beit_dsv2_gptneo.py: 43 modules, 1576 lines
Relative error of output 0 in the simulator: 3.505e-03
Relative error of output 1 in the simulator: 6.065e-03
Relative error of output 2 in the simulator: 6.448e-03
1 passed
~~~

## What the pass rests on

The check passed with relative errors of 3.505e-03, 6.065e-03 and 6.448e-03. The moved tables cs, kcs and gates rest on the new ring waits in weights.tables, since k.load's s.sp increment marks issue rather than arrival (stream.py 8-9). Question: where do the libraries raise or describe RaceCondition, and does that text tie it to ordering or to time?

~~~text
$ grep -rnE 'RaceCondition|race detector|race_detect|uninitialized|potentially conflicting' lib/concourse
(library or docs, not printed)
~~~

The preceding lines gave the passing result and leave open how weights.tables stands after the change, whose hunk adds a loop of ring waits for nine loads ahead of the first gpsimd instruction. Question: what are the exact lines of that loop in the changed file, and which reads of cs, kcs and gates follow it on other engines?

~~~text
$ cat -n src/dsv2/weights.py | sed -n '48,80p'
48	    nc.gpsimd.wait_ge(s.act, whole[1])
49	    nc.gpsimd.tensor_copy(w[:, :, :, 192:224], w[:, :, :, 160:192])
50	    nc.gpsimd.tensor_copy(w[:, :, :, 224:256], w[:, :, :, 128:160]).then_inc(s.pool, 1)
51	    return pe, act, dve, pool + 1
52	def tables(nc, arena, c, t, s, scale):
53	    for name in ("cs0", "cs1", "cs2", "cs3", "kcs0", "kcs1", "kcs2", "kcs3", "gates"):
54	        load = NUMBER["dsv2." + name]
55	        nc.gpsimd.wait_ge(s.ring[load % RING], 16 * (load // RING + 1))
56	    nc.gpsimd.tensor_scalar(t.cs[:, :, 64:96], t.cs[:, :, 64:96], -1.0, None, ALU.mult).then_inc(s.pool, 1)
57	    nc.gpsimd.tensor_scalar(t.kcs[:, 64:96], t.kcs[:, 64:96], -1.0, None, ALU.mult)
58	    nc.gpsimd.tensor_copy(t.gates[0:64, 1, :], t.gates[0:64, 0, :]).then_inc(s.pool, 1)
59	    nc.vector.memset(t.gates[64:128, 1, :], 1.0)
60	    out = arena.bank16(7)
61	    nc.tensor.wait_ge(s.pool, 1)
62	    for i in range(3):
63	        turn = nc.tensor.transpose(out[:, i * 128:(i + 1) * 128], t.cs[:, i, :], c.eye[:])
64	    turn.then_inc(s.pe, 1)
65	    nc.vector.wait_ge(s.pe, 1)
66	    nc.vector.tensor_scalar(t.qtab[:], out[:, 0:384], scale, None, ALU.mult).then_inc(s.dve, 1)
67	    return 1, 0, 1, 2
~~~

The grep pointed to lib/concourse/race_detector.pyi, where lines 41, 42 and 44 define RaceCondition and two of its subclasses; it did not show whether ordering or time decides. weights.py 53-55 holds the nine ring waits, and line 61 makes PE wait for the pool increment that follows them. Question: does that stub describe DMA completion by what the waits prove?

~~~text
$ cat -n lib/concourse/race_detector.pyi | sed -n '1,60p'
(library or docs, not printed)
~~~

Lines 25-28 of the stub name a clock key and the fields of a completion proof; the lines read do not state the rule. The nine ring waits at weights.py 53-55 stand before the first gpsimd access to cs, kcs and gates. Question: does the run fail with the race detector's name when this loop alone is removed?

The loop at lines 53-55 of src/dsv2/weights.py makes gpsimd wait for the arrival of the nine loads of cs, kcs and gates. k.load releases these tiles through s.sp, which stream.py line 9 increments after issue, not arrival. Without the loop gpsimd negates part of cs and kcs and copies gates while nothing orders it after the DMA writes, so the race detector should raise RaceCondition on one of these tiles.

~~~diff
--- a/src/dsv2/weights.py
+++ b/src/dsv2/weights.py
@@ -50,9 +50,6 @@
     nc.gpsimd.tensor_copy(w[:, :, :, 224:256], w[:, :, :, 128:160]).then_inc(s.pool, 1)
     return pe, act, dve, pool + 1
 def tables(nc, arena, c, t, s, scale):
-    for name in ("cs0", "cs1", "cs2", "cs3", "kcs0", "kcs1", "kcs2", "kcs3", "gates"):
-        load = NUMBER["dsv2." + name]
-        nc.gpsimd.wait_ge(s.ring[load % RING], 16 * (load // RING + 1))
     nc.gpsimd.tensor_scalar(t.cs[:, :, 64:96], t.cs[:, :, 64:96], -1.0, None, ALU.mult).then_inc(s.pool, 1)
     nc.gpsimd.tensor_scalar(t.kcs[:, 64:96], t.kcs[:, 64:96], -1.0, None, ALU.mult)
     nc.gpsimd.tensor_copy(t.gates[0:64, 1, :], t.gates[0:64, 0, :]).then_inc(s.pool, 1)
~~~

A data race: the build succeeds, and the race detector raises RaceCondition in the run, likely at the gpsimd tensor_scalar on dsv2.cs in tables against the sync DMA write of that tile.

~~~text
tile_stack_beit_dsv2_gptneo.py: 43 modules, 1573 lines
E   concourse.bass_interp.WorkerRaceCondition: Worker process crashed during simulation: 1 (exit code 1), 2 (exit code 1), 3 (exit code 1), 4 (exit code 1), 5 (exit code 1), 6 (exit code 1), 7 (exit code 1), 8 (exit code 1)
E   Worker 1 raised bass_rust.RaceCondition: Single-core race (core 0)
E   READ(timed_kernel/dsv2.cs_166) without proper synchronization with prior op WRITE(timed_kernel/dsv2.cs_166) that updates ring18 to 16, but this READ only waited on ring18 >= 0. The prior op is SDMA packets on HWDGE queue of SP (qSPDynamicHW) engines 0,1,2,3,4,5,6,7,8,9,10,11,12,13,14,15 (#18 on engine 0).
E   Prior Instruction I-335 :  SP DMACopy out=[dt.bfloat16@timed_kernel/dsv2.cs_166_set+64:[[384, 128], [128, 3], [1, 32]]] in=[dt.bfloat16@dsv2_sin_set:[[32, 128], [4096, 3], [1, 32]]] queue=qSPDynamicHW mode=Copy oob_is_err=True cce_op=AluOpType.bypass single_packet=False ant_dge_precooked=True  update:S[ring18]+=16 layer=timed_kernel
E   Current Instruction I-712 :  PL TensorScalarPtr wait:S[pool]>=6 out=[dt.bfloat16@timed_kernel/dsv2.cs_166_set+64:[[384, 128], [128, 3], [1, 32]]] in=[dt.bfloat16@timed_kernel/dsv2.cs_166_set+64:[[384, 128], [128, 3], [1, 32]], -1] op0=AluOpType.mult reverse0=False op1=AluOpType.bypass reverse1=False apply_transpose=False is_tensor_scalar_addr=False is_scalar_tensor_tensor=False is_tensor_tensor_scan=False negate_second_output=False  update:S[pool]++1 layer=timed_kernel
E   Prior WRITE AP: PhysicalAccessPattern(ap=[[384, 128], [128, 3], [1, 32]], offset=64, dtype=dt.bfloat16, dynamic_ap_info=None, memref='timed_kernel/dsv2.cs_166', memsetref='timed_kernel/dsv2.cs_166_set', shape_register=None, bass_ap=None)
E   Current READ AP: PhysicalAccessPattern(ap=[[384, 128], [128, 3], [1, 32]], offset=64, dtype=dt.bfloat16, dynamic_ap_info=None, memref='timed_kernel/dsv2.cs_166', memsetref='timed_kernel/dsv2.cs_166_set', shape_register=None, bass_ap=None)
E   Shadow view of prior WRITE:295
E   Shadow view of current READ:295
E   Prior Instruction Traceback:
E     File "test_sim_stack_beit_dsv2_gptneo.py", line 1161, in test_tile_stack_beit_dsv2_gptneo
E       _rtest()
E     File "test_sim_stack_beit_dsv2_gptneo.py", line 867, in test_tile_stack_beit_dsv2_gptneo
E       _ret = tile_stack_beit_dsv2_gptneo_kernel(tc, ins, outs)
E     File "src/main.py:6, in tile_stack_beit_dsv2_gptneo_kernel
E       schedule__run(tc, ins, outs)
E     File "src/schedule.py:31, in schedule__run
E       beit_stages__start(k)
E     File "src/beit/stages.py:30, in beit_stages__start
E       k.load(done, "beit.xown", "dsv2.gates", [t.xown, t.bob, t.lsa, t.wo, k.d.wqr, k.d.wkvr, k.d.cs, k.d.kcs, k.d.gates])
E     File "src/schedule.py:27, in load
E       common_stream__issue(self.nc, self.s, self.loads, first, last)
E     File "src/common/stream.py:8, in common_stream__issue
E       nc.sync.dma_start(dst, src).then_inc(s.ring[n % common_sems__RING], 16)
E   Current Instruction Traceback:
E     File "test_sim_stack_beit_dsv2_gptneo.py", line 1161, in test_tile_stack_beit_dsv2_gptneo
E       _rtest()
E     File "test_sim_stack_beit_dsv2_gptneo.py", line 867, in test_tile_stack_beit_dsv2_gptneo
E       _ret = tile_stack_beit_dsv2_gptneo_kernel(tc, ins, outs)
E     File "src/main.py:6, in tile_stack_beit_dsv2_gptneo_kernel
E       schedule__run(tc, ins, outs)
E     File "src/schedule.py:34, in schedule__run
E       dsv2_stages__start(k)
E     File "src/dsv2/stages.py:13, in dsv2_stages__start
E       at = dsv2_weights__tables(nc, k.arena, c, t, s, dsv2_config__SCALE)
E     File "src/dsv2/weights.py:53, in dsv2_weights__tables
E       nc.gpsimd.tensor_scalar(t.cs[:, :, 64:96], t.cs[:, :, 64:96], -1.0, None, dsv2_weights__ALU.mult).then_inc(s.pool, 1)
E   caused by RuntimeError: in instruction I-712: OpDebugInfo(OpDebugInfoData { op_name: None, tensorizer_id: None, filename: Some("tile_stack_beit_dsv2_gptneo.py"), lineno: Some(611), bass_funcname: Some("dsv2_weights__tables"), kernel_name: Some("test_tile_stack_beit_dsv2_gptneo:timed_kernel"), 
E   (The other workers' errors are in this exception's `raised`, and on stderr.)
1 failed
~~~

## Why

The change moves the loads of dsv2.cs, dsv2.kcs and dsv2.gates from plain dma_start calls to k.load, where stream.py raises s.sp after the last issue without waiting for arrival. Nine ring waits at the head of tables in src/dsv2/weights.py hold gpsimd until those loads arrive. With them the check passed; with all nine removed the race detector raised RaceCondition: the gpsimd read of dsv2.cs had waited on ring18 only for >= 0, while the SP DMA write updates it to 16. The message names cs alone; kcs, gates and the rest of the change were not isolated. In stream.issue a load's arrival raises its ring semaphore, while s.sp follows the issue; in the two runs, gpsimd reading cs behind the ring waits held, and without them it raced.

Read before the verdict: src/schedule.py:1-60, src/common/stream.py:1-40, src/gptneo/out_proj.py:1-30, src/beit/plan.py:1-75, src/common/consts.py:1-45, src/dsv2/down.py:1-45.
